# Will this change to a Trainium2 kernel pass its check?

The kernel runs 3 model parts in a row (lintf, moonenc, read2) on the 8 cores of one Trainium2 chip. It is written with Tile and Bass and kept as a source tree under src/, which a build step joins into one file. The check builds it, runs it in the instruction-level simulator with the race detector on, and compares the outputs with a reference. The source before the change passes.

## The change

~~~diff
--- a/src/moonenc/config.py
+++ b/src/moonenc/config.py
@@ -8,5 +8,5 @@
 ROW = 64
 PE_A, AC_A, DV_A, PO_A = 5, 5, 12, 1
 PE_B, AC_B, DV_B = 4, 1, 5
-PE_C, AC_C, DV_C, PO_C = 8, 5, 9, 1
+PE_C, AC_C, DV_C, PO_C = 9, 6, 9, 1
 
--- a/src/moonenc/mlp.py
+++ b/src/moonenc/mlp.py
@@ -12,39 +12,46 @@
     pe0, dv0 = l * C.PE_C, l * C.DV_C
     pe.wait_ge(T.land_mix[l], 16)
     x = M.mixA[:].rearrange("p s e -> p (s e)").rearrange("p (c b) -> p b c", b=4)
-    out = banks.half(K.pairs, 0)
-    mm.turn(pe, K.c.ident, [(out[: C.KP, b * C.OWN : (b + 1) * C.OWN], x[:, b, :]) for b in range(4)]).then_inc(T.peC, 1)
-    dve.wait_ge(T.peC, pe0 + 1)
-    dve.tensor_copy(M.mT[:].rearrange("p b t -> p (b t)"), out[: C.KP, : 4 * C.OWN]).then_inc(T.dvC, 1)
+    for n in range(2):
+        out = banks.half(K.pairs, 7 * n)
+        mm.turn(pe, K.c.ident, [(out[: C.KP, b * C.OWN : (b + 1) * C.OWN], x[:, 2 * n + b, :]) for b in range(2)]).then_inc(T.peC, 1)
+    for n, engine in enumerate((dve, K.act)):
+        src, dst = banks.half(K.pairs, 7 * n)[: C.KP, : 2 * C.OWN], M.mT[:, 2 * n : 2 * n + 2, :].rearrange("p b t -> p (b t)")
+        engine.wait_ge(T.peC, pe0 + n + 1)
+        if n == 0:
+            dve.tensor_copy(dst, src).then_inc(T.dvC, 1)
+        else:
+            K.act.activation(dst, src, AF.Copy).then_inc(T.acC, 1)
     wait_load(K, f"wo{l}")
     warm.spin(pe, K.c.ident, banks.bank(K.pairs, 6), 2)
     pe.wait_ge(T.dvC, dv0 + 1)
+    pe.wait_ge(T.acC, l * C.AC_C + 1)
     acc = banks.bank(K.pairs, 1)[: C.OWN, : C.D]
     mm.chain(pe, acc, [(M.mT[:, b, :], M.w["o"][:, b, :]) for b in range(C.KB)]).then_inc(T.peC, 1)
-    dve.wait_ge(T.peC, pe0 + 2)
+    dve.wait_ge(T.peC, pe0 + 3)
     dve.tensor_tensor(M.x[:], acc, M.x0 if l == 0 else M.x[:], OP.add).then_inc(T.dvC, 1)
     dve.wait_ge(T.dvC, dv0 + 2)
     meanwhile()
     normed.rows(K, M.x[:], T.dvC, T.poC, l * C.PO_C, dv0 + 2)
-    normed.turned(K, M.hM, C.GAIN + 2 * l + 1, 1, T.peC, T.acC, T.dvC, pe0 + 2, l * C.AC_C, dv0 + 2)
+    normed.turned(K, M.hM, C.GAIN + 2 * l + 1, 1, T.peC, T.acC, T.dvC, pe0 + 3, l * C.AC_C + 1, dv0 + 2)
 def hidden(K, l):
     pe, act, M, T = K.pe, K.act, K.m, K.mm
     wait_load(K, f"up{l}")
     wait_load(K, f"b_up{l}")
     warm.spin(pe, K.c.ident, banks.bank(K.pairs, 6), 2)
-    pe.wait_ge(T.dvC, l * C.DV_C + 8)
-    pe.wait_ge(T.acC, l * C.AC_C + 2)
     m = 0
     for g, count in enumerate(C.UP):
         acc = banks.bank(K.pairs, 4 + g)
         for n in range(count):
-            pairs = []
-            for b in range(C.KB):
+            for b in normed.ORDER:
+                if m + n == 0:
+                    normed.wait_block(K, b, T.acC, T.dvC, l * C.AC_C + 1, l * C.DV_C + 2)
                 k = C.KP + (b == C.KB - 1)
-                pairs.append((M.up[:k, b, :].rearrange("p (c m) -> p m c", m=C.HB)[:, m + n, :], M.hM[:k, b, :]))
-            last = mm.chain(pe, acc[:, n * C.OWN : (n + 1) * C.OWN], pairs)
+                w = M.up[:k, b, :].rearrange("p (c m) -> p m c", m=C.HB)[:, m + n, :]
+                out = acc[:, n * C.OWN : (n + 1) * C.OWN]
+                last = pe.matmul(out, w, M.hM[:k, b, :], start=b == 0, stop=b == 3, skip_group_check=True)
         last.then_inc(T.peC, 1)
-        act.wait_ge(T.peC, l * C.PE_C + 5 + g)
+        act.wait_ge(T.peC, l * C.PE_C + 6 + g)
         dst = M.hid[:, m : m + count, :].rearrange("p m t -> p (m t)")
         act.activation(dst, acc[:, : count * C.OWN], AF.Gelu_apprx_tanh).then_inc(T.acC, 1)
         m += count
@@ -58,10 +65,10 @@
     wait_load(K, f"dn{l}")
     m = 0
     for g, count in enumerate(C.UP):
-        pe.wait_ge(T.acC, l * C.AC_C + 3 + g)
+        pe.wait_ge(T.acC, l * C.AC_C + 4 + g)
         last = mm.chain(pe, acc, [(M.hid[:, m + n, :], M.dn[:, m + n, :]) for n in range(count)], start=False, stop=g == 2)
         m += count
     last.then_inc(T.peC, 1)
-    dve.wait_ge(T.peC, l * C.PE_C + 8)
+    dve.wait_ge(T.peC, l * C.PE_C + 9)
     dve.tensor_tensor(M.x[:] if l == 0 else M.y[:], acc, M.x[:], OP.add).then_inc(T.dvC, 1)
 
--- a/src/moonenc/normed.py
+++ b/src/moonenc/normed.py
@@ -33,4 +33,7 @@
                 K.dve.tensor_scalar(dst, src, g, None, OP.mult).then_inc(mark, 1)
             else:
                 K.act.activation(dst, src, AF.Copy, scale=g).then_inc(mark, 1)
+ORDER = (0, 2, 1, 3)
+def wait_block(K, b, ac, dv, ac0, dv0):
+    K.pe.wait_ge(dv if b < 2 else ac, dv0 + 5 + b if b < 2 else ac0 + b - 1)
 
--- a/src/moonenc/project.py
+++ b/src/moonenc/project.py
@@ -1,7 +1,8 @@
-from src.common import banks, exchange, mm
+from src.common import banks, exchange
 from src.common.names import AF, OP
 from src.common.stream import RING
 from src.moonenc import config as C
+from src.moonenc import normed
 from src.order import N
 def tables(K):
     pool, c, M = K.pool, K.c, K.mm
@@ -11,12 +12,15 @@
     pool.tensor_copy(c.turn[:, 1], c.turn_raw[:]).then_inc(M.vec, 1)
 def sums(K, l):
     pe, M, T = K.pe, K.m, K.mm
-    pe.wait_ge(T.dvA, l * C.DV_A + 6)
-    pe.wait_ge(T.acA, l * C.AC_A + 2)
     for n, name in enumerate("qkv"):
         load = N[f"m.w{name}{l}"]
         pe.wait_ge(K.ring[load % RING], 16 * (load // RING + 1))
-        mm.chain(pe, banks.bank(K.pairs, 2 + n)[: C.OWN, : C.D], [(M.hT[:, b, :], M.w[name][:, b, :]) for b in range(C.KB)]).then_inc(T.peA, 1)
+        out = banks.bank(K.pairs, 2 + n)[: C.OWN, : C.D]
+        for b in normed.ORDER:
+            if n == 0:
+                normed.wait_block(K, b, T.acA, T.dvA, l * C.AC_A, l * C.DV_A)
+            last = pe.matmul(out, M.hT[:, b, :], M.w[name][:, b, :], start=b == 0, stop=b == 3)
+        last.then_inc(T.peA, 1)
 def turn_by_position(K, l):
     act, dve, pool, M, T = K.act, K.dve, K.pool, K.m, K.mm
     pe0, ac0, dv0 = l * C.PE_A, l * C.AC_A, l * C.DV_A
--- a/src/order.py
+++ b/src/order.py
@@ -10,7 +10,7 @@
     ("lm", "land_h3", 16), ("lm", "out_h", 64), "r.tab0", "m.wq0", "m.wk0", "m.wv0",
     ("lm", "land_p3", 16), ("lm", "out_p", 64), "m.wo0", "r.tab1",
     ("mm", "land_qkv0", 16), ("mm", "out_qkv0", 16), "m.dn0", "m.wq1", "m.wk1", "m.wv1",
-    ("mm", "land_mix0", 16), ("mm", "out_mix0", 16), "r.tab2", ("mm", "peC", 2), "m.wo1", ("mm", "peC", 7), "m.up1", "m.b_up1",
+    ("mm", "land_mix0", 16), ("mm", "out_mix0", 16), "r.tab2", ("mm", "peC", 3), "m.wo1", ("mm", "peC", 8), "m.up1", "m.b_up1",
     ("mm", "land_qkv1", 16), ("mm", "out_qkv1", 16), "m.dn1", "r.tab3",
     ("mm", "land_mix1", 16), ("mm", "out_mix1", 16), "r.tab4", "r.tab5", "r.gate", "r.up", "r.wd", "r.g_m", "r.g_out",
 )
~~~

## Review

The change splits the mix transposition in src/moonenc/mlp.py into two halves, both transposed by PE and copied out by two engines, and moves block waits into matmul loops. Which lines of src/moonenc/mlp.py set the waits and banks before the change?

~~~text
$ cat -n src/moonenc/mlp.py | sed -n '1,75p'
1	from src.common import banks, mm, warm
2	from src.common.names import AF, OP, P
3	from src.common.stream import RING
4	from src.moonenc import config as C
5	from src.moonenc import normed
6	from src.order import N
7	def wait_load(K, name):
8	    n = N["m." + name]
9	    K.pe.wait_ge(K.ring[n % RING], 16 * (n // RING + 1))
10	def merge(K, l, meanwhile):
11	    pe, dve, M, T = K.pe, K.dve, K.m, K.mm
12	    pe0, dv0 = l * C.PE_C, l * C.DV_C
13	    pe.wait_ge(T.land_mix[l], 16)
14	    x = M.mixA[:].rearrange("p s e -> p (s e)").rearrange("p (c b) -> p b c", b=4)
15	    out = banks.half(K.pairs, 0)
16	    mm.turn(pe, K.c.ident, [(out[: C.KP, b * C.OWN : (b + 1) * C.OWN], x[:, b, :]) for b in range(4)]).then_inc(T.peC, 1)
17	    dve.wait_ge(T.peC, pe0 + 1)
18	    dve.tensor_copy(M.mT[:].rearrange("p b t -> p (b t)"), out[: C.KP, : 4 * C.OWN]).then_inc(T.dvC, 1)
19	    wait_load(K, f"wo{l}")
20	    warm.spin(pe, K.c.ident, banks.bank(K.pairs, 6), 2)
21	    pe.wait_ge(T.dvC, dv0 + 1)
22	    acc = banks.bank(K.pairs, 1)[: C.OWN, : C.D]
23	    mm.chain(pe, acc, [(M.mT[:, b, :], M.w["o"][:, b, :]) for b in range(C.KB)]).then_inc(T.peC, 1)
24	    dve.wait_ge(T.peC, pe0 + 2)
25	    dve.tensor_tensor(M.x[:], acc, M.x0 if l == 0 else M.x[:], OP.add).then_inc(T.dvC, 1)
26	    dve.wait_ge(T.dvC, dv0 + 2)
27	    meanwhile()
28	    normed.rows(K, M.x[:], T.dvC, T.poC, l * C.PO_C, dv0 + 2)
29	    normed.turned(K, M.hM, C.GAIN + 2 * l + 1, 1, T.peC, T.acC, T.dvC, pe0 + 2, l * C.AC_C, dv0 + 2)
30	def hidden(K, l):
31	    pe, act, M, T = K.pe, K.act, K.m, K.mm
32	    wait_load(K, f"up{l}")
33	    wait_load(K, f"b_up{l}")
34	    warm.spin(pe, K.c.ident, banks.bank(K.pairs, 6), 2)
35	    pe.wait_ge(T.dvC, l * C.DV_C + 8)
36	    pe.wait_ge(T.acC, l * C.AC_C + 2)
37	    m = 0
38	    for g, count in enumerate(C.UP):
39	        acc = banks.bank(K.pairs, 4 + g)
40	        for n in range(count):
41	            pairs = []
42	            for b in range(C.KB):
43	                k = C.KP + (b == C.KB - 1)
44	                pairs.append((M.up[:k, b, :].rearrange("p (c m) -> p m c", m=C.HB)[:, m + n, :], M.hM[:k, b, :]))
45	            last = mm.chain(pe, acc[:, n * C.OWN : (n + 1) * C.OWN], pairs)
46	        last.then_inc(T.peC, 1)
47	        act.wait_ge(T.peC, l * C.PE_C + 5 + g)
48	        dst = M.hid[:, m : m + count, :].rearrange("p m t -> p (m t)")
49	        act.activation(dst, acc[:, : count * C.OWN], AF.Gelu_apprx_tanh).then_inc(T.acC, 1)
50	        m += count
51	    act.preload_act_table(AF.Exp)
52	def second(K, l):
53	    pe, dve, M, T = K.pe, K.dve, K.m, K.mm
54	    acc = banks.bank(K.pairs, 0)[: C.OWN, : C.D]
55	    row = slice(C.ROW, C.ROW + 1)
56	    wait_load(K, "b_dn")
57	    mm.chain(pe, acc, [(K.c.ones[row, : C.OWN], K.c.rows[row, l * C.D : (l + 1) * C.D])], stop=False)
58	    wait_load(K, f"dn{l}")
59	    m = 0
60	    for g, count in enumerate(C.UP):
61	        pe.wait_ge(T.acC, l * C.AC_C + 3 + g)
62	        last = mm.chain(pe, acc, [(M.hid[:, m + n, :], M.dn[:, m + n, :]) for n in range(count)], start=False, stop=g == 2)
63	        m += count
64	    last.then_inc(T.peC, 1)
65	    dve.wait_ge(T.peC, l * C.PE_C + 8)
66	    dve.tensor_tensor(M.x[:] if l == 0 else M.y[:], acc, M.x[:], OP.add).then_inc(T.dvC, 1)
~~~

Those lines showed the old waits: merge waits for dvC at line 21, hidden waits for dvC plus 8 and acC plus 2 at lines 35 and 36, and the banks used are half 0 and banks 0, 1, 4 and up, and 6. Which engines and which counts do the lines of src/moonenc/normed.py use for each transposed block?

~~~text
$ cat -n src/moonenc/normed.py | sed -n '1,60p'
1	from src.common import banks, mm, norm
2	from src.common.names import AF, OP
3	from src.moonenc import config as C
4	def rows(K, x, dv, po, po0, dv0, meanwhile=None):
5	    dve, pool, M = K.dve, K.pool, K.m
6	    var = M.mv[:, 1:2]
7	    norm.moments(dve, M.st, x, C.D).then_inc(dv, 1)
8	    dve.wait_ge(dv, dv0 + 1)
9	    dve.bn_aggr(M.mv[:], M.st[:]).then_inc(dv, 1)
10	    dve.wait_ge(dv, dv0 + 2)
11	    dve.tensor_scalar(var, var, C.EPS, None, OP.add).then_inc(dv, 1)
12	    pool.wait_ge(dv, dv0 + 3)
13	    norm.inverse(pool, M.rstd[:], var, K.c.half[: C.OWN]).then_inc(po, 1)
14	    if meanwhile:
15	        meanwhile()
16	    dve.wait_ge(po, po0 + 1)
17	    norm.center(dve, M.xh[:], x, M.mv[:, 0:1], M.rstd[:]).then_inc(dv, 1)
18	def turned(K, out, gain, pair, pe, ac, dv, pe0, ac0, dv0):
19	    x = K.m.xh[:].rearrange("p (c b) -> p b c", b=4)
20	    K.pe.wait_ge(dv, dv0 + 4)
21	    for n in range(2):
22	        bank = banks.half(K.pairs, 2 * pair + n)
23	        pairs = [(bank[: C.KP, b * C.OWN : (b + 1) * C.OWN], x[:, 2 * n + b, :]) for b in range(2)]
24	        mm.turn(K.pe, K.c.ident, pairs).then_inc(pe, 1)
25	    for n, engine, mark in ((0, K.dve, dv), (1, K.act, ac)):
26	        bank = banks.half(K.pairs, 2 * pair + n)
27	        engine.wait_ge(pe, pe0 + n + 1)
28	        for b in range(2):
29	            src, dst = bank[: C.KP, b * C.OWN : (b + 1) * C.OWN], out[: C.KP, 2 * n + b, :]
30	            at = gain + 4 * (2 * n + b)
31	            g = K.c.cols[: C.KP, at : at + 1]
32	            if n == 0:
33	                K.dve.tensor_scalar(dst, src, g, None, OP.mult).then_inc(mark, 1)
34	            else:
35	                K.act.activation(dst, src, AF.Copy, scale=g).then_inc(mark, 1)
~~~

normed.turned writes blocks 0 and 1 on DVE and 2 and 3 on ACT, each with one increment, after four DVE increments in rows, so wait_block counts of plus 5, 6 and ac plus 1, 2 agree. Open hazards: half 7's bytes against bank 6 or other banks, counts in mixed orders, the start flag, and ACT order. Which lines of src define and use the banks?

~~~text
$ grep -rnE 'banks\.|def (bank|half|chain|turn|spin)|pairs\b.*=' src
src/schedule.py:23:    K.pairs, K.ring, K.c = banks.place(nc), stream.ring(tc), Consts(nc)
src/common/mm.py:1:def chain(pe, out, pairs, start=True, stop=True):
src/common/mm.py:2:    pairs = list(pairs)
src/common/mm.py:4:        last = pe.matmul(out, lhsT, rhs, start=start and n == 0, stop=stop and n == len(pairs) - 1, skip_group_check=True)
src/common/mm.py:6:def turn(pe, ident, pairs):
src/common/warm.py:2:def spin(pe, ident, bank, count):
src/common/banks.py:4:def bank(pairs, k):
src/common/banks.py:6:def half(pairs, k):
src/common/vectors.py:2:def turn(pe, c, psum, at, n, width, blocks):
src/moonenc/mlp.py:15:    out = banks.half(K.pairs, 0)
src/moonenc/mlp.py:20:    warm.spin(pe, K.c.ident, banks.bank(K.pairs, 6), 2)
src/moonenc/mlp.py:22:    acc = banks.bank(K.pairs, 1)[: C.OWN, : C.D]
src/moonenc/mlp.py:34:    warm.spin(pe, K.c.ident, banks.bank(K.pairs, 6), 2)
src/moonenc/mlp.py:39:        acc = banks.bank(K.pairs, 4 + g)
src/moonenc/mlp.py:41:            pairs = []
src/moonenc/mlp.py:44:                pairs.append((M.up[:k, b, :].rearrange("p (c m) -> p m c", m=C.HB)[:, m + n, :], M.hM[:k, b, :]))
src/moonenc/mlp.py:54:    acc = banks.bank(K.pairs, 0)[: C.OWN, : C.D]
src/moonenc/project.py:19:        mm.chain(pe, banks.bank(K.pairs, 2 + n)[: C.OWN, : C.D], [(M.hT[:, b, :], M.w[name][:, b, :]) for b in range(C.KB)]).then_inc(T.peA, 1)
src/moonenc/project.py:20:def turn_by_position(K, l):
src/moonenc/project.py:23:    qk = K.pairs[1][: C.OWN, :, : C.D].rearrange("p t (h e) -> p t h e", e=C.E)
src/moonenc/project.py:27:    v = banks.bank(K.pairs, 4)[: C.OWN, : C.D].rearrange("p (h e) -> p h e", e=C.E)
src/moonenc/normed.py:18:def turned(K, out, gain, pair, pe, ac, dv, pe0, ac0, dv0):
src/moonenc/normed.py:22:        bank = banks.half(K.pairs, 2 * pair + n)
src/moonenc/normed.py:23:        pairs = [(bank[: C.KP, b * C.OWN : (b + 1) * C.OWN], x[:, 2 * n + b, :]) for b in range(2)]
src/moonenc/normed.py:26:        bank = banks.half(K.pairs, 2 * pair + n)
src/moonenc/attend.py:8:    k0, k1, q0, q1 = (banks.half(K.pairs, n)[:52] for n in (4, 5, 7, 6))
src/moonenc/attend.py:10:        pairs = [(out[:, n * P : (n + 1) * P], x[:, i, cols]) for n, i in enumerate(tiles)]
src/moonenc/attend.py:41:def turned(K, l, i):
src/moonenc/attend.py:48:    out = banks.half(K.pairs, 4 + i % 2)
src/moonenc/attend.py:52:    T, src, dst = K.mm, banks.half(K.pairs, 4 + i % 2)[:, :768], K.m.pT[:, i % 2].rearrange("p t q -> p (t q)")
src/moonenc/attend.py:66:    out = banks.bank(K.pairs, 6)[:, i * 52 : (i + 1) * 52]
src/moonenc/attend.py:74:    out = banks.bank(K.pairs, 6)[:, :312].rearrange("p (i e) -> p i e", e=52)
src/moonenc/attend.py:79:    def spin(count):
src/moonenc/attend.py:80:        warm.spin(K.pe, K.c.ident, banks.bank(K.pairs, 7), count)
src/moonenc/program.py:15:    def spin(bank, count):
src/moonenc/program.py:16:        warm.spin(K.pe, K.c.ident, banks.bank(K.pairs, bank), count)
src/read2/readout.py:7:    a, b = (banks.half(K.pairs, n) for n in (2, 3))
src/read2/readout.py:47:def turned(K, g):
src/read2/readout.py:52:    out = banks.half(K.pairs, 4 + g % 2)
src/read2/readout.py:63:    out, total, final = K.pairs[3][:, :, : C.HALF], R.stat[:, 1:2], g == C.GROUPS - 1
(92 lines in all)
~~~

The counts peC and acC rise by one per layer, so each fixed wait on them elsewhere could be met at the wrong time. Which lines of src name these semaphores or the PE_C, AC_C and DV_C constants?

~~~text
$ grep -rnE '(pe|ac|dv|po)C\b|(PE|AC|DV|PO)_C\b' src
src/order.py:13:    ("mm", "land_mix0", 16), ("mm", "out_mix0", 16), "r.tab2", ("mm", "peC", 2), "m.wo1", ("mm", "peC", 7), "m.up1", "m.b_up1",
src/moonenc/config.py:11:PE_C, AC_C, DV_C, PO_C = 8, 5, 9, 1
src/moonenc/mlp.py:12:    pe0, dv0 = l * C.PE_C, l * C.DV_C
src/moonenc/mlp.py:16:    mm.turn(pe, K.c.ident, [(out[: C.KP, b * C.OWN : (b + 1) * C.OWN], x[:, b, :]) for b in range(4)]).then_inc(T.peC, 1)
src/moonenc/mlp.py:17:    dve.wait_ge(T.peC, pe0 + 1)
src/moonenc/mlp.py:18:    dve.tensor_copy(M.mT[:].rearrange("p b t -> p (b t)"), out[: C.KP, : 4 * C.OWN]).then_inc(T.dvC, 1)
src/moonenc/mlp.py:21:    pe.wait_ge(T.dvC, dv0 + 1)
src/moonenc/mlp.py:23:    mm.chain(pe, acc, [(M.mT[:, b, :], M.w["o"][:, b, :]) for b in range(C.KB)]).then_inc(T.peC, 1)
src/moonenc/mlp.py:24:    dve.wait_ge(T.peC, pe0 + 2)
src/moonenc/mlp.py:25:    dve.tensor_tensor(M.x[:], acc, M.x0 if l == 0 else M.x[:], OP.add).then_inc(T.dvC, 1)
src/moonenc/mlp.py:26:    dve.wait_ge(T.dvC, dv0 + 2)
src/moonenc/mlp.py:28:    normed.rows(K, M.x[:], T.dvC, T.poC, l * C.PO_C, dv0 + 2)
src/moonenc/mlp.py:29:    normed.turned(K, M.hM, C.GAIN + 2 * l + 1, 1, T.peC, T.acC, T.dvC, pe0 + 2, l * C.AC_C, dv0 + 2)
src/moonenc/mlp.py:35:    pe.wait_ge(T.dvC, l * C.DV_C + 8)
src/moonenc/mlp.py:36:    pe.wait_ge(T.acC, l * C.AC_C + 2)
src/moonenc/mlp.py:46:        last.then_inc(T.peC, 1)
src/moonenc/mlp.py:47:        act.wait_ge(T.peC, l * C.PE_C + 5 + g)
src/moonenc/mlp.py:49:        act.activation(dst, acc[:, : count * C.OWN], AF.Gelu_apprx_tanh).then_inc(T.acC, 1)
src/moonenc/mlp.py:61:        pe.wait_ge(T.acC, l * C.AC_C + 3 + g)
src/moonenc/mlp.py:64:    last.then_inc(T.peC, 1)
src/moonenc/mlp.py:65:    dve.wait_ge(T.peC, l * C.PE_C + 8)
src/moonenc/mlp.py:66:    dve.tensor_tensor(M.x[:] if l == 0 else M.y[:], acc, M.x[:], OP.add).then_inc(T.dvC, 1)
src/moonenc/plan.py:35:NAMES = ("peA", "acA", "dvA", "poA", "peB", "acB", "dvB", "sc", "mx", "ex", "tn", "evd", "eva", "va", "peC", "acC", "dvC", "poC", "vec")
src/moonenc/program.py:24:        K.dve.wait_ge(K.lm.y if l == 0 else T.dvC, 1 if l == 0 else C.DV_C)
src/read2/plan.py:51:NAMES = ("pe", "ac", "dv", "po", "fp", "fd", "fa", "sc", "mx", "ex", "tn", "ev", "va", "acc", "peC", "acC", "dvC", "sent")
src/read2/program.py:11:    K.dve.wait_ge(K.mm.dvC, 18)
src/read2/combine.py:9:    dve.tensor_reduce(least, minus, AX.X, OP.min).then_inc(T.dvC, 1)
src/read2/combine.py:10:    act.wait_ge(T.dvC, 1)
src/read2/combine.py:11:    act.activation(R.cf[:], minus, AF.Exp, scale=-1.0, bias=least).then_inc(T.acC, 1)
src/read2/combine.py:12:    dve.wait_ge(T.acC, 1)
src/read2/combine.py:13:    dve.scalar_tensor_tensor(R.cs[:], R.cf[:], 1.0, sums, OP.mult, OP.mult, accum_out=total).then_inc(T.dvC, 1)
src/read2/combine.py:14:    dve.wait_ge(T.dvC, 2)
src/read2/combine.py:15:    dve.reciprocal(total, total).then_inc(T.dvC, 1)
src/read2/combine.py:16:    dve.wait_ge(T.dvC, 3)
src/read2/combine.py:17:    dve.tensor_scalar(R.cs[:], R.cf[:], total, None, OP.mult).then_inc(T.dvC, 1)
src/read2/combine.py:18:    dve.wait_ge(T.dvC, 4)
src/read2/combine.py:21:    dve.tensor_tensor(R.wide[:], R.cs[:].unsqueeze(2).to_broadcast(shape), one.unsqueeze(1).to_broadcast(shape), OP.mult).then_inc(T.dvC, 1)
src/read2/combine.py:22:    pe.wait_ge(T.dvC, 5)
src/read2/combine.py:24:    mm.chain(pe, out, [(R.wide[:].rearrange("p s r -> p (s r)"), one)]).then_inc(T.peC, 1)
src/read2/combine.py:25:    dve.wait_ge(T.peC, 1)
(49 lines in all)
~~~

The listed waits, from before the change, fit 8 peC, 5 acC and 9 dvC increments per layer, and the diff renumbers them for 9, 6 and an unchanged 9; read2/program.py line 11 waits on mm.dvC at 18; the printed lists were shortened, and the bank formula is still unread. How does src/common/banks.py map a half to bytes?

~~~text
$ cat -n src/common/banks.py | sed -n '1,30p'
1	from src.common.names import BF, F32, P
2	def place(nc):
3	    return [nc.alloc_psum_tensor(f"pair{k}", [P, 2, 512], F32) for k in range(4)]
4	def bank(pairs, k):
5	    return pairs[k // 2][:, k % 2, :]
6	def half(pairs, k):
7	    return pairs[k // 2][:, k % 2, :].bitcast(BF)
~~~

Banks.half takes all of one bank, so half 7 is bank 7. Attend uses halves 4 to 7, bank 6 and bank 7 in src/moonenc/attend.py, which is the stage before the mix, so half 7 may still hold live data. Which writers and readers of those banks do its lines show, and what orders them?

~~~text
$ cat -n src/moonenc/attend.py | sed -n '1,80p'
1	from src.common import banks, exchange, mm, softmax, warm
2	from src.common.names import AF, OP, P
3	from src.moonenc import config as C
4	def heads(K, l):
5	    pe, act, dve, M, T = K.pe, K.act, K.dve, K.m, K.mm
6	    x, pe0 = M.qkvA, l * C.PE_B
7	    pe.wait_ge(T.land_qkv[l], 16)
8	    k0, k1, q0, q1 = (banks.half(K.pairs, n)[:52] for n in (4, 5, 7, 6))
9	    for out, tiles, cols in ((k0, range(3), slice(52, 104)), (k1, range(3, 6), slice(52, 104)), (q0, range(1), slice(0, 52)), (q1, range(1, 6), slice(0, 52))):
10	        pairs = [(out[:, n * P : (n + 1) * P], x[:, i, cols]) for n, i in enumerate(tiles)]
11	        mm.turn(pe, K.c.ident, pairs).then_inc(T.peB, 1)
12	    act.wait_ge(T.peB, pe0 + 2)
13	    act.activation(M.kT[:52, 384:], k1[:, :384], AF.Copy).then_inc(T.acB, 1)
14	    for n, (dst, src) in enumerate(((M.kT[:52, :384], k0[:, :384]), (M.qT[:52, :P], q0[:, :P]), (M.qT[:52, P:], q1[:, : 5 * P]))):
15	        dve.wait_ge(T.peB, pe0 + (1, 3, 4)[n])
16	        dve.tensor_copy(dst, src).then_inc(T.dvB, 1)
17	def moved(l, i):
18	    on_act = sum(t <= i for t in C.ON_ACT)
19	    return l * len(C.ON_ACT) + on_act, l * (6 - len(C.ON_ACT)) + i + 1 - on_act
20	def scores(K, l, i):
21	    pe, M, T = K.pe, K.m, K.mm
22	    if i < 2:
23	        pe.wait_ge(T.dvB, l * C.DV_B + 2 + i)
24	        pe.wait_ge(T.acB, l * C.AC_B + 1)
25	    if i >= 2:
26	        pe.wait_ge(T.ex, 6 * l + i - 1)
27	    for n in range(2):
28	        out = K.pairs[i % 2][:, n, :384]
29	        last = pe.matmul(out, M.qT[:, i * P : (i + 1) * P], M.kT[:, n * 384 : (n + 1) * 384], start=True, stop=True)
30	    last.then_inc(T.sc, 1)
31	def row_max(K, l, i):
32	    K.dve.wait_ge(K.mm.sc, 6 * l + i + 1)
33	    softmax.minus_max(K.dve, K.m.nm[:, i : i + 1], K.pairs[i % 2][:, :, :384]).then_inc(K.mm.mx, 1)
34	def weights(K, l, i):
35	    act, M, T = K.act, K.m, K.mm
36	    act.wait_ge(T.mx, 6 * l + i + 1)
37	    if i >= 2:
38	        act.wait_ge(T.tn, 6 * l + i - 1)
39	    pr = M.pr[:, i % 2, :].rearrange("p (n k) -> p n k", n=2)
40	    softmax.exps(act, pr, K.pairs[i % 2][:, :, :384], M.nm[:, i : i + 1], M.rs[:, i : i + 1]).then_inc(T.ex, 1)
41	def turned(K, l, i):
42	    pe, T = K.pe, K.mm
43	    pe.wait_ge(T.ex, 6 * l + i + 1)
44	    if i >= 2:
45	        a, d = moved(l, i - 2)
46	        pe.wait_ge(T.eva, a)
47	        pe.wait_ge(T.evd, d)
48	    out = banks.half(K.pairs, 4 + i % 2)
49	    pr = K.m.pr[:, i % 2, :]
50	    mm.turn(pe, K.c.ident, [(out[:, t * P : (t + 1) * P], pr[:, t * P : (t + 1) * P]) for t in range(6)]).then_inc(T.tn, 1)
51	def out_of_psum(K, l, i):
52	    T, src, dst = K.mm, banks.half(K.pairs, 4 + i % 2)[:, :768], K.m.pT[:, i % 2].rearrange("p t q -> p (t q)")
53	    engine = K.act if i in C.ON_ACT else K.dve
54	    engine.wait_ge(T.tn, 6 * l + i + 1)
55	    if i >= 2:
56	        engine.wait_ge(T.va, 6 * l + i - 1)
57	    if i in C.ON_ACT:
58	        K.act.activation(dst, src, AF.Copy).then_inc(T.eva, 1)
59	    else:
60	        K.dve.tensor_copy(dst, src).then_inc(T.evd, 1)
61	def values(K, l, i):
62	    pe, M, T = K.pe, K.m, K.mm
63	    a, d = moved(l, i)
64	    pe.wait_ge(T.eva, a)
65	    pe.wait_ge(T.evd, d)
66	    out = banks.bank(K.pairs, 6)[:, i * 52 : (i + 1) * 52]
67	    mm.chain(pe, out, [(M.pT[:, i % 2, t, :], M.qkvA[:, t, 104:156]) for t in range(6)]).then_inc(T.va, 1)
68	def divided(K, l):
69	    dve, pool, M, T = K.dve, K.pool, K.m, K.mm
70	    dve.wait_ge(T.ex, 6 * l + 6)
71	    dve.reciprocal(M.rs[:], M.rs[:]).then_inc(T.dvB, 1)
72	    dve.wait_ge(T.va, 6 * l + 6)
73	    dve.wait_ge(T.dvB, l * C.DV_B + 4)
74	    out = banks.bank(K.pairs, 6)[:, :312].rearrange("p (i e) -> p i e", e=52)
75	    dve.tensor_tensor(M.mix[:], out, M.rs[:].unsqueeze(2).to_broadcast([P, 6, 52]), OP.mult).then_inc(T.dvB, 1)
76	    pool.wait_ge(T.dvB, l * C.DV_B + 5)
77	    exchange.scatter(pool, M.mixA[:], M.mix[:], T.land_mix[l], getattr(T, f"out_mix{l}"), "R (S r) i e -> S (i r) R e", r=16)
78	def run(K, l):
79	    def spin(count):
80	        warm.spin(K.pe, K.c.ident, banks.bank(K.pairs, 7), count)
~~~

The engine order around merge decides whether ACT and PE may block, and src/moonenc/program.py holds a spin on a bank and the DVE wait at line 24. In which order does the program issue attention, merge, hidden and second, and which bank does its spin write?

~~~text
$ cat -n src/moonenc/program.py | sed -n '1,60p'
1	from src.common import banks, warm
2	from src.lintf import config as LC
3	from src.lintf import late
4	from src.moonenc import attend, mlp, normed, project
5	from src.moonenc import config as C
6	from src.read2 import fill
7	from src.read2.config import WINDOWS
8	def prepare(K):
9	    K.pool.memset(K.m.hM[96:, 3, :], 1.0).then_inc(K.mm.vec, 1)
10	    for n, t in enumerate((K.m.qT, K.m.kT)):
11	        K.pool.wait_ge(K.mm.vec, 3 + n)
12	        K.pool.memset(t[:], 0.0).then_inc(K.mm.vec, 1)
13	def run(K):
14	    M, T = K.m, K.mm
15	    def spin(bank, count):
16	        warm.spin(K.pe, K.c.ident, banks.bank(K.pairs, bank), count)
17	    for n, sends in (("ready", 1), ("mix", 1), ("h", 4), ("p", 4)):
18	        K.pool.wait_ge(getattr(K.lm, "out_" + n), 16 * sends)
19	    K.pool.sem_inc(T.vec, 1)
20	    for e in (K.pe, K.act, K.dve):
21	        e.wait_ge(T.vec, 6)
22	    fill.wait_all(K, K.pe, WINDOWS[0].stop)
23	    for l in range(2):
24	        K.dve.wait_ge(K.lm.y if l == 0 else T.dvC, 1 if l == 0 else C.DV_C)
25	        normed.rows(K, M.x0 if l == 0 else M.x[:], T.dvA, T.poA, l * C.PO_A, l * C.DV_A)
26	        if l == 0:
27	            late.window(K, LC.LATE_WINDOWS[0])
28	            spin(4, 2)
29	        else:
30	            fill.window(K, WINDOWS[1])
31	            spin(4, 4)
32	        normed.turned(K, M.hT, C.GAIN + 2 * l, 0, T.peA, T.acA, T.dvA, l * C.PE_A, l * C.AC_A, l * C.DV_A)
33	        spin(4, 2)
34	        project.sums(K, l)
35	        project.turn_by_position(K, l)
36	        if l == 0:
37	            late.window(K, LC.LATE_WINDOWS[1])
38	            spin(0, 6)
39	            late.send(K, 0)
40	            late.wait_all(K, K.pe, LC.LATE_WINDOWS[1].stop)
41	        else:
42	            fill.window(K, WINDOWS[2])
43	            spin(0, 6)
44	            fill.wait_all(K, K.pe, WINDOWS[2].stop)
45	        attend.run(K, l)
46	        if l == 0:
47	            late.window(K, LC.LATE_WINDOWS[2])
48	            spin(0, 3)
49	            mlp.merge(K, l, lambda: (late.window(K, LC.LATE_WINDOWS[3]), spin(0, 6)))
50	            late.send(K, 1)
51	            late.wait_all(K, K.pe, 12)
52	        else:
53	            late.total(K, 1)
54	            spin(0, 3)
55	            mlp.merge(K, l, lambda: (fill.window(K, WINDOWS[3]), spin(0, 5), K.pe.wait_ge(K.lm.y, 3)))
56	            fill.wait_all(K, K.pe, WINDOWS[3].stop)
57	        mlp.hidden(K, l)
58	        mlp.second(K, l)
~~~

Attend spins on bank 7 and uses it for q0; hidden has banks 4 and up. The late and fill windows interleave with merge in src/moonenc/program.py. Which banks does src/lintf/late.py use, and on which engines?

~~~text
$ cat -n src/lintf/late.py | sed -n '1,80p'
1	from src.common import banks, exchange, gaps, mm
2	from src.common.names import AF, OP, P
3	from src.lintf import config as C
4	def columns(n):
5	    return slice(C.NEXT + C.LATE_N * n, C.NEXT + C.LATE_N * (n + 1))
6	def window(K, units):
7	    pe, act, dve, L, M = K.pe, K.act, K.dve, K.l, K.lm
8	    for u in units:
9	        i, at = u // 2, columns(u % 2)
10	        gaps.wait_bank(pe, M.bd, M.ba, C.LATE, u)
11	        acc = banks.bank(K.pairs, C.LATE[u][0])[:, : C.LATE_N]
12	        mm.chain(pe, acc, [(L.hid[:, m, i * P : (i + 1) * P], L.wd[:, m, at]) for m in range(4)]).then_inc(M.bp, 1)
13	        if C.LATE[u][1] == "dve":
14	            dve.wait_ge(M.bp, u + 1)
15	            dve.tensor_copy(L.part[:, i, at], acc).then_inc(M.bd, 1)
16	        else:
17	            act.wait_ge(M.bp, u + 1)
18	            act.activation(L.part[:, i, at], acc, AF.Copy).then_inc(M.ba, 1)
19	def send(K, half):
20	    pool, L, M = K.pool, K.l, K.lm
21	    pool.wait_ge(K.mm.land_qkv0, 16)
22	    gaps.wait_all(pool, M.bd, M.ba, C.LATE, 6 * half + 6)
23	    tiles, at = slice(3 * half, 3 * half + 3), slice(C.NEXT, C.D)
24	    mark = M.land_b1 if half else M.land_b0
25	    exchange.scatter(pool, L.got[:, tiles, at], L.part[:, tiles, at], mark, M.out_b, "R (S r) i c -> S (R r) i c", r=16)
26	def total(K, pair):
27	    pe, dve, L, M, c = K.pe, K.dve, K.l, K.lm, K.c
28	    pe.wait_ge(M.land_b0, 16)
29	    pe.wait_ge(M.land_b1, 16)
30	    row = slice(C.ROW_D, C.ROW_D + 1)
31	    for n in range(2):
32	        at = columns(n)
33	        pairs = [(c.ones[row, :96], c.rows[row, at])] + [(c.pick[:, 80 - 16 * i : 176 - 16 * i], L.got[:, i, at]) for i in range(6)]
34	        acc = banks.bank(K.pairs, 2 * pair + n)[:96, : C.LATE_N]
35	        mm.chain(pe, acc, pairs).then_inc(M.bs, 1)
36	        dve.wait_ge(M.bs, n + 1)
37	        dve.tensor_tensor(L.y[:, at], acc, L.x2[:, at], OP.add).then_inc(M.y, 1)
38	def wait_all(K, engine, units):
39	    gaps.wait_all(engine, K.lm.bd, K.lm.ba, C.LATE, units)
~~~

Attend.run, from line 78 of src/moonenc/attend.py, first defines a spin on bank 7, and heads writes half 7, so bank 7 has a writer before merge. In which order do the last lines of run issue spins, values and divided?

~~~text
$ cat -n src/moonenc/attend.py | sed -n '78,115p'
78	def run(K, l):
79	    def spin(count):
80	        warm.spin(K.pe, K.c.ident, banks.bank(K.pairs, 7), count)
81	    heads(K, l)
82	    for i in range(2):
83	        scores(K, l, i)
84	        row_max(K, l, i)
85	    spin(3)
86	    for i in range(C.TILES):
87	        weights(K, l, i)
88	        if i and i - 1 in C.ON_ACT:
89	            out_of_psum(K, l, i - 1)
90	        if i + 2 < C.TILES:
91	            scores(K, l, i + 2)
92	            row_max(K, l, i + 2)
93	        turned(K, l, i)
94	        if i not in C.ON_ACT:
95	            out_of_psum(K, l, i)
96	        if i:
97	            values(K, l, i - 1)
98	        spin(1)
99	    values(K, l, C.TILES - 1)
100	    divided(K, l)
101	    K.act.preload_act_table(AF.Gelu_apprx_tanh)
~~~

The late windows take each unit's bank from the first element of its LATE entry, attend ends with values into bank 6, divided and a preload on ACT, and no wait written in merge before its transposes names a window. Which banks and engines does LATE give to each unit, and what units are in each window?

~~~text
$ grep -rnE 'FILL|LATE|WINDOWS|ON_ACT' src
src/schedule.py:17:from src.read2.config import FILL
src/schedule.py:65:        fill.wait_all(K, K.pool, len(FILL))
src/moonenc/config.py:6:ON_ACT = (1, 4)
src/moonenc/attend.py:18:    on_act = sum(t <= i for t in C.ON_ACT)
src/moonenc/attend.py:19:    return l * len(C.ON_ACT) + on_act, l * (6 - len(C.ON_ACT)) + i + 1 - on_act
src/moonenc/attend.py:53:    engine = K.act if i in C.ON_ACT else K.dve
src/moonenc/attend.py:57:    if i in C.ON_ACT:
src/moonenc/attend.py:88:        if i and i - 1 in C.ON_ACT:
src/moonenc/attend.py:94:        if i not in C.ON_ACT:
src/moonenc/program.py:7:from src.read2.config import WINDOWS
src/moonenc/program.py:22:    fill.wait_all(K, K.pe, WINDOWS[0].stop)
src/moonenc/program.py:27:            late.window(K, LC.LATE_WINDOWS[0])
src/moonenc/program.py:30:            fill.window(K, WINDOWS[1])
src/moonenc/program.py:37:            late.window(K, LC.LATE_WINDOWS[1])
src/moonenc/program.py:40:            late.wait_all(K, K.pe, LC.LATE_WINDOWS[1].stop)
src/moonenc/program.py:42:            fill.window(K, WINDOWS[2])
src/moonenc/program.py:44:            fill.wait_all(K, K.pe, WINDOWS[2].stop)
src/moonenc/program.py:47:            late.window(K, LC.LATE_WINDOWS[2])
src/moonenc/program.py:49:            mlp.merge(K, l, lambda: (late.window(K, LC.LATE_WINDOWS[3]), spin(0, 6)))
src/moonenc/program.py:55:            mlp.merge(K, l, lambda: (fill.window(K, WINDOWS[3]), spin(0, 5), K.pe.wait_ge(K.lm.y, 3)))
src/moonenc/program.py:56:            fill.wait_all(K, K.pe, WINDOWS[3].stop)
src/read2/config.py:6:_WINDOWS = (
src/read2/config.py:12:FILL = sum(_WINDOWS, ())
src/read2/config.py:13:_ENDS = [sum(map(len, _WINDOWS[: n + 1])) for n in range(len(_WINDOWS))]
src/read2/config.py:14:WINDOWS = [range(end - len(w), end) for w, end in zip(_WINDOWS, _ENDS)]
src/read2/fill.py:7:    gaps.wait_all(engine, K.rm.fd, K.rm.fa, C.FILL, units)
src/read2/fill.py:12:        gaps.wait_bank(pe, K.rm.fd, K.rm.fa, C.FILL, u)
src/read2/fill.py:15:        out = banks.half(K.pairs, C.FILL[u][0])
src/read2/fill.py:24:        if C.FILL[u][1] != engine:
src/read2/fill.py:27:        src = banks.half(K.pairs, C.FILL[u][0])
src/read2/program.py:3:from src.read2.config import WINDOWS
src/read2/program.py:13:    fill.window(K, WINDOWS[4])
src/read2/program.py:18:    fill.window(K, WINDOWS[5])
src/read2/program.py:22:    fill.window(K, WINDOWS[6])
src/lintf/config.py:6:NEXT, LATE_N = 416, 304
src/lintf/config.py:7:LATE = ((5, "act"), (7, "act"), (6, "act"), (5, "act"), (7, "dve"), (6, "act"), (5, "dve"), (7, "dve"), (4, "act"), (5, "dve"), (7, "act"), (6, "act"))
src/lintf/config.py:8:LATE_WINDOWS = (range(0, 3), range(3, 7), range(7, 10), range(10, 12))
src/lintf/late.py:5:    return slice(C.NEXT + C.LATE_N * n, C.NEXT + C.LATE_N * (n + 1))
src/lintf/late.py:10:        gaps.wait_bank(pe, M.bd, M.ba, C.LATE, u)
src/lintf/late.py:11:        acc = banks.bank(K.pairs, C.LATE[u][0])[:, : C.LATE_N]
(46 lines in all)
~~~

LATE gives unit 7 bank 7 with a DVE copy, and window 2 of layer 0 is units 7 to 9, so merge's new write of half 7 may meet a pending DVE read. Window units wait for their bank through gaps.wait_bank before the PE writes it, and wait_all blocks on units. What exactly do the lines of src/common/gaps.py wait on?

~~~text
$ cat -n src/common/gaps.py | sed -n '1,40p'
1	def moved(table, u):
2	    engine = table[u][1]
3	    return engine, sum(e == engine for _, e in table[: u + 1])
4	def wait_out(engine, dve_mark, act_mark, table, u):
5	    by, count = moved(table, u)
6	    engine.wait_ge(dve_mark if by == "dve" else act_mark, count)
7	def wait_all(engine, dve_mark, act_mark, table, units):
8	    for by, mark in (("dve", dve_mark), ("act", act_mark)):
9	        engine.wait_ge(mark, sum(e == by for _, e in table[:units]))
10	def wait_bank(engine, dve_mark, act_mark, table, u):
11	    before = [w for w in range(u) if table[w][0] == table[u][0]]
12	    if before:
13	        wait_out(engine, dve_mark, act_mark, table, before[-1])
~~~

wait_bank makes unit 9 wait for unit 6 in bank 5, and unit 8, the first in bank 4, for none. Layer 1 waits for FILL window 2 before attend. Does the check report the bank 7 conflict?

## Verdict

1. The change puts mix blocks 2 and 3 in half 7, copies them on ACT, and splits PE waits by block.
2. Counts close: normed.py lines 7 to 17 give four dv increments and lines 25 to 35 two each on dv and ac. Layer totals become peC 9, acC 6, dvC 9, matching wait_block, the Gelu waits and order.py's 3 and 8.
3. Block order 0, 2, 1, 3 keeps start first and stop last. In PE's instruction list a wait precedes the first use of each block.
4. Merge's ACT copy waits for PE transposes that do not wait for that copy, so no cycle was found.
5. Layer 1 bank 7: program.py line 44 waits for FILL window 2 before attend; window 3 follows the PE wait on acC.
6. Layer 0 bank 7 stays open and weighs most. program.py line 47 issues LATE units 7 to 9; unit 7 is (7, "dve"), so late.py lines 12 to 15 write bank 7 and DVE copies 304 float32 columns. Merge's transposes formerly wrote bank 0. PE now transposes into bank 7 after land_mix alone. That comes from divided, whose DVE increment (attend.py line 75) precedes unit 7's copy. gaps.py makes unit 9 wait for unit 6 and unit 8 for none; unit 10's wait for unit 7 comes after merge's transposes.
7. The DVE read and the PE write overlap unordered: data race.

Forecast: data race.

## The check

~~~text
tile_stack_lintf_moonenc_read2.py: 41 modules, 1676 lines
E   concourse.bass_interp.WorkerRaceCondition: Worker process crashed during simulation: 2 (exit code 1), 4 (exit code 1), 6 (exit code 1), 7 (exit code 1), 8 (exit code 1)
E   Worker 2 raised bass_rust.PsumBankConflict: PSUM bank conflict (core 1): PE WRITE(pair3) and the earlier DVE READ(pair3) both use PSUM bank 7, partitions 0-31, and nothing orders them: the earlier instruction is DVE instruction #100 and engine PE is only synchronized with DVE instructions through #99. Two engines may not access one 2048-byte PSUM bank within the same 32-partition quadrant at the same time, reads included and whether or not their bytes overlap (here partitions 0-127 on DVE and 0-103 on PE): the bank is one single-ported RAM per partition and the hardware does not arbitrate. On trn2 the NEFF runs to completion and NRT reports TRAINIUM_NC_ERROR_TYPE_PSUM_COLLISION (NRT_EXEC_COMPLETED_WITH_ERR, code 1004), a colliding read can return corrupted data and a colliding Activation or DVE write is mostly dropped; measured for every pairing of a PE write, an Activation read or write and a DVE read or write in one block, clean across quadrants and across banks. Order the two with a semaphore wait, or put them on different banks. (neuron-cc's scheduler fences such pairs, in a 
E   Prior Instruction I-1540 : DVE TensorCopy wait:S[l_bp]>=8 out=[dt.bfloat16@timed_kernel/l_part_117_set+3792:[[6144, 128], [1, 304]]] in=[dt.float32@pair3_set+512:[[1024, 128], [1, 304]]]  update:S[l_bd]++1 layer=timed_kernel
E   Current Instruction I-1560 :  PE Matmult out=[dt.bfloat16@pair3_set+1024:[[2048, 104], [1, 96]]] in=[dt.bfloat16@timed_kernel/c_ident_94_set:[[128, 96], [1, 96]], dt.bfloat16@timed_kernel/m_mixA_145_set+2:[[416, 96], [4, 104]]] start_tensor_calc=True stop_tensor_calc=True is_transpose=True tile_size=(128, 128) tile_position=(0, 0)  layer=timed_kernel
E   Prior READ AP: PhysicalAccessPattern(ap=[[1024, 128], [1, 304]], offset=512, dtype=dt.float32, dynamic_ap_info=None, memref='pair3', memsetref='pair3_set', shape_register=None, bass_ap=None)
E   Current WRITE AP: PhysicalAccessPattern(ap=[[2048, 104], [1, 96]], offset=1024, dtype=dt.bfloat16, dynamic_ap_info=None, memref='pair3', memsetref='pair3_set', shape_register=None, bass_ap=None)
E   Prior Instruction Traceback:
E     File "test_sim_stack_lintf_moonenc_read2.py", line 1161, in test_tile_stack_lintf_moonenc_read2
E       _rtest()
E     File "test_sim_stack_lintf_moonenc_read2.py", line 867, in test_tile_stack_lintf_moonenc_read2
E       _ret = tile_stack_lintf_moonenc_read2_kernel(tc, ins, outs)
E     File "src/main.py:12, in tile_stack_lintf_moonenc_read2_kernel
E       schedule__run(tc, ins, outs)
E     File "src/schedule.py:62, in schedule__run
E       moonenc_program__run(K)
E     File "src/moonenc/program.py:47, in moonenc_program__run
E       lintf_late__window(K, lintf_config__LATE_WINDOWS[2])
E     File "src/lintf/late.py:15, in lintf_late__window
E       dve.tensor_copy(L.part[:, i, at], acc).then_inc(M.bd, 1)
E   Current Instruction Traceback:
E     File "test_sim_stack_lintf_moonenc_read2.py", line 1161, in test_tile_stack_lintf_moonenc_read2
E       _rtest()
E     File "test_sim_stack_lintf_moonenc_read2.py", line 867, in test_tile_stack_lintf_moonenc_read2
E       _ret = tile_stack_lintf_moonenc_read2_kernel(tc, ins, outs)
E     File "src/main.py:12, in tile_stack_lintf_moonenc_read2_kernel
E       schedule__run(tc, ins, outs)
E     File "src/schedule.py:62, in schedule__run
E       moonenc_program__run(K)
E     File "src/moonenc/program.py:49, in moonenc_program__run
E       moonenc_mlp__merge(K, l, lambda: (lintf_late__window(K, lintf_config__LATE_WINDOWS[3]), spin(0, 6)))
E     File "src/moonenc/mlp.py:17, in moonenc_mlp__merge
E       common_mm__turn(pe, K.c.ident, [(out[: moonenc_config__KP, b * moonenc_config__OWN : (b + 1) * moonenc_config__OWN], x[:, 2 * n + b, :]) for b in range(2)]).then_inc(T.peC, 1)
E     File "src/common/mm.py:9, in common_mm__turn
E       last = pe.transpose(out, src, ident[:rows, :rows])
E   (The other workers' errors are in this exception's `raised`, and on stderr.)
1 failed
~~~

## Finding the cause

The check reported the bank 7 conflict: PE knew DVE through instruction 99, while unit 7's copy is instruction 100. Attend lines 28 to 40 leave banks 0 and 1 to the scores, which are done by then. What are the exact lines of merge now, and what stands between both transposes and the chain into bank 1?

~~~text
$ cat -n src/moonenc/mlp.py | sed -n '10,37p'
10	def merge(K, l, meanwhile):
11	    pe, dve, M, T = K.pe, K.dve, K.m, K.mm
12	    pe0, dv0 = l * C.PE_C, l * C.DV_C
13	    pe.wait_ge(T.land_mix[l], 16)
14	    x = M.mixA[:].rearrange("p s e -> p (s e)").rearrange("p (c b) -> p b c", b=4)
15	    for n in range(2):
16	        out = banks.half(K.pairs, 7 * n)
17	        mm.turn(pe, K.c.ident, [(out[: C.KP, b * C.OWN : (b + 1) * C.OWN], x[:, 2 * n + b, :]) for b in range(2)]).then_inc(T.peC, 1)
18	    for n, engine in enumerate((dve, K.act)):
19	        src, dst = banks.half(K.pairs, 7 * n)[: C.KP, : 2 * C.OWN], M.mT[:, 2 * n : 2 * n + 2, :].rearrange("p b t -> p (b t)")
20	        engine.wait_ge(T.peC, pe0 + n + 1)
21	        if n == 0:
22	            dve.tensor_copy(dst, src).then_inc(T.dvC, 1)
23	        else:
24	            K.act.activation(dst, src, AF.Copy).then_inc(T.acC, 1)
25	    wait_load(K, f"wo{l}")
26	    warm.spin(pe, K.c.ident, banks.bank(K.pairs, 6), 2)
27	    pe.wait_ge(T.dvC, dv0 + 1)
28	    pe.wait_ge(T.acC, l * C.AC_C + 1)
29	    acc = banks.bank(K.pairs, 1)[: C.OWN, : C.D]
30	    mm.chain(pe, acc, [(M.mT[:, b, :], M.w["o"][:, b, :]) for b in range(C.KB)]).then_inc(T.peC, 1)
31	    dve.wait_ge(T.peC, pe0 + 3)
32	    dve.tensor_tensor(M.x[:], acc, M.x0 if l == 0 else M.x[:], OP.add).then_inc(T.dvC, 1)
33	    dve.wait_ge(T.dvC, dv0 + 2)
34	    meanwhile()
35	    normed.rows(K, M.x[:], T.dvC, T.poC, l * C.PO_C, dv0 + 2)
36	    normed.turned(K, M.hM, C.GAIN + 2 * l + 1, 1, T.peC, T.acC, T.dvC, pe0 + 3, l * C.AC_C + 1, dv0 + 2)
37	def hidden(K, l):
~~~

The printed report is cut inside its text and names worker 2 in detail; workers 4, 6, 7 and 8 are listed too. Does check.log hold a different error for any other worker?

~~~text
$ grep -rnE 'raised |RaceCondition|BankConflict|Current Instruction I|Prior Instruction I' check.log
299:E   concourse.bass_interp.WorkerRaceCondition: Worker process crashed during simulation: 2 (exit code 1), 4 (exit code 1), 6 (exit code 1), 7 (exit code 1), 8 (exit code 1)
300:E   Worker 2 raised bass_rust.PsumBankConflict: PSUM bank conflict (core 1): PE WRITE(pair3) and the earlier DVE READ(pair3) both use PSUM bank 7, partitions 0-31, and nothing orders them: the earlier instruction is DVE instruction #100 and engine PE is only synchronized with DVE instructions through #99. Two engin
302:E   Prior Instruction I-1540 : DVE TensorCopy wait:S[l_bp]>=8 out=[dt.bfloat16@timed_kernel/l_part_117_set+3792:[[6144, 128], [1, 304]]] in=[dt.float32@pair3_set+512:[[1024, 128], [1, 304]]]  update:S[l_bd]++1 layer=timed_kernel
303:E   Current Instruction I-1560 :  PE Matmult out=[dt.bfloat16@pair3_set+1024:[[2048, 104], [1, 96]]] in=[dt.bfloat16@timed_kernel/c_ident_94_set:[[128, 96], [1, 96]], dt.bfloat16@timed_kernel/m_mixA_145_set+2:[[416, 96], [4, 104]]] start_tensor_calc=True stop_tensor_calc=True is_transpose=True tile_size=(128, 128)
~~~

The current lines show the two uses of half 7 at lines 16 and 19, and PE waits on dvC and acC at lines 27 and 28 before the chain into bank 1. The listing details the conflict of worker 2, that is core 1, and names workers 4, 6, 7 and 8 as crashed without their messages; it shows no different error. Does the kernel pass with half 1 in place of half 7?

The message names a PSUM bank conflict: the PE transpose at src/moonenc/mlp.py line 17 writes bank 7 while the DVE copy at src/lintf/late.py line 15 is not ordered before it. The copy belongs to LATE unit 7, issued at src/moonenc/program.py line 47. Before the transposes merge has PE wait for land_mix, which does not cover the copy: the report has PE synchronized with DVE through instruction 99, and the copy is instruction 100. The change set it off by moving blocks 2 and 3 from bank 0 to banks.half(K.pairs, 7 * n). Bank 1 lies free there: attention's last reads of pair 0 by ACT are awaited by PE through ex in src/moonenc/attend.py line 43. The later chain into bank 1 already waits for both copies at lines 27 and 28.

~~~diff
--- a/src/moonenc/mlp.py
+++ b/src/moonenc/mlp.py
@@ -13,10 +13,10 @@
     pe.wait_ge(T.land_mix[l], 16)
     x = M.mixA[:].rearrange("p s e -> p (s e)").rearrange("p (c b) -> p b c", b=4)
     for n in range(2):
-        out = banks.half(K.pairs, 7 * n)
+        out = banks.half(K.pairs, n)
         mm.turn(pe, K.c.ident, [(out[: C.KP, b * C.OWN : (b + 1) * C.OWN], x[:, 2 * n + b, :]) for b in range(2)]).then_inc(T.peC, 1)
     for n, engine in enumerate((dve, K.act)):
-        src, dst = banks.half(K.pairs, 7 * n)[: C.KP, : 2 * C.OWN], M.mT[:, 2 * n : 2 * n + 2, :].rearrange("p b t -> p (b t)")
+        src, dst = banks.half(K.pairs, n)[: C.KP, : 2 * C.OWN], M.mT[:, 2 * n : 2 * n + 2, :].rearrange("p b t -> p (b t)")
         engine.wait_ge(T.peC, pe0 + n + 1)
         if n == 0:
             dve.tensor_copy(dst, src).then_inc(T.dvC, 1)
~~~

The check likely passes: the two transposes use banks 0 and 1, which have no pending reader in either layer, the copies still run on DVE and ACT in parallel, and the chain into bank 1 starts after both copies. No wait is added and the counts of peC, acC and dvC stay as they are.

~~~text
tile_stack_lintf_moonenc_read2.py: 41 modules, 1676 lines
Relative error of output 0 in the simulator: 3.094e-03
Relative error of output 1 in the simulator: 3.559e-03
Relative error of output 2 in the simulator: 8.780e-03
1 passed
~~~

The fix was run again with one part left out at a time (lines of the changed kernel):
- src/moonenc/mlp.py:16: needed; without it: E   concourse.bass_interp.WorkerRaceCondition: Worker process crashed during simulation: 1 (exit code 1), 2 (exit code 1), 3 (exit code 1), 4 (exit code 1), 5 (exit code 1), 6 (exit code 1), 8 (exit c
- src/moonenc/mlp.py:19: needed; without it: E   concourse.bass_interp.WorkerRaceCondition: Worker process crashed during simulation: 1 (exit code 1), 2 (exit code 1), 4 (exit code 1), 5 (exit code 1), 6 (exit code 1), 7 (exit code 1), 8 (exit c

## Why

In layer 0, src/moonenc/program.py line 47 issues LATE unit 7: PE fills PSUM bank 7 and DVE copies it out at src/lintf/late.py line 15. The change put mix blocks 2 and 3 in half 7, which is bank 7. Merge's PE wait for land_mix does not cover that copy: divided's DVE increment, which releases the scatter, comes before it. The check raised PsumBankConflict on bank 7: the copy was DVE instruction 100, and PE was synchronized with DVE through 99. With half 1 instead and no wait added, the kernel passed; bank 7 with an added wait was not run.

Merge's transposes held in bank 0, and in banks 0 and 1, whose attention readers PE had awaited through ex, and failed in bank 7, where no earlier PE wait covered unit 7's DVE copy.

Read before the verdict: src/moonenc/mlp.py:1-75, src/moonenc/normed.py:1-60, src/common/banks.py:1-30, src/moonenc/attend.py:1-80, src/moonenc/program.py:1-60, src/lintf/late.py:1-80, src/moonenc/attend.py:78-115, src/common/gaps.py:1-40.
